# Will this change to a Trainium2 kernel pass its check?

The kernel runs 3 model parts in a row (ast, sdxl, stablelm) on the 8 cores of one Trainium2 chip. It is written with Tile and Bass and kept as a source tree under src/, which a build step joins into one file. The check builds it, runs it in the instruction-level simulator with the race detector on, and compares the outputs with a reference. The source before the change passes.

## The change

~~~diff
--- a/src/common/arena.py
+++ b/src/common/arena.py
@@ -2,7 +2,7 @@
 BANK = 2048
 RINGS = {
     "one": (0, 1, 2, 3, 4, 5, 6, 7),
-    "scores": (0, 2, 4), "turned": (6,), "mixed": (7,),
+    "scores": (0, 2), "turned": (4, 5), "mixed": (6, 7),
     "second": (4, 5),
     "spare": (0, 1, 2, 3),
     "cross": (0, 1, 2), "cross_turned": (4, 5), "cross_mixed": (6, 7),
--- a/src/common/attend.py
+++ b/src/common/attend.py
@@ -9,8 +9,9 @@
     def __init__(self, env, split, keys, values, outs):
         mem, self.env, self.split, self.keys, self.values, self.outs = env.mem, env, split, keys, values, outs
         self.n, self.groups = split.units, split.full + 1
-        self.scores = [mem.bank([P, 2, 512], F32, ring="scores") for _ in range(3)]
-        self.flipped, self.acc = mem.bank([P, 512], F32, ring="turned"), mem.bank([P, 512], F32, ring="mixed")
+        self.scores = [mem.bank([P, 2, 512], F32, ring="scores") for _ in range(2)]
+        self.flips = [mem.bank([P, 512], F32, ring="turned") for _ in range(2)]
+        self.accs = [mem.bank([P, 512], F32, ring="mixed") for _ in range(2)]
         self.p = [mem.tile("p", [P, TILES, P], BF16) for _ in range(4)]
         self.tops = [mem.tile("top", [P, 1], F32) for _ in range(4)]
         self.sums, self.invs = ([mem.tile(name, [P, TILES], F32) for _ in range(self.groups)] for name in ("sums", "inv"))
@@ -21,9 +22,9 @@
         if (name, u) in self.marks:
             self.s.need(engine, self.marks[name, u])
     def score(self, u):
-        nc, s, g = self.env.nc, self.scores[u % 3], u // TILES
+        nc, s, g = self.env.nc, self.scores[u % 2], u // TILES
         rows, keys = (slice(0, P), self.keys[0]) if g < 2 else (slice(0, HEAD), self.keys[1])
-        self.need(nc.tensor, "weighed", u - 3)
+        self.need(nc.tensor, "weighed", u - 2)
         for j in range(2):
             last = nc.tensor.matmul(
                 s[:, j, :KEYS], lhsT=self.env.units[rows, u].rearrange("p r j -> p (r j)"),
@@ -33,35 +34,35 @@
     def top(self, u):
         nc = self.env.nc
         self.need(nc.vector, "scored", u)
-        self.did("topped", u, nc.vector.tensor_reduce(out=self.tops[u % 4][:], in_=self.scores[u % 3][:, :, :KEYS], axis=AXIS.XY, op=ALU.max, negate=True), self.s.dve)
+        self.did("topped", u, nc.vector.tensor_reduce(out=self.tops[u % 4][:], in_=self.scores[u % 2][:, :, :KEYS], axis=AXIS.XY, op=ALU.max, negate=True), self.s.dve)
     def weigh(self, u):
-        nc, s, p, (g, i) = self.env.nc, self.scores[u % 3], self.p[u % 4], divmod(u, TILES)
+        nc, s, p, (g, i) = self.env.nc, self.scores[u % 2], self.p[u % 4], divmod(u, TILES)
         self.need(nc.scalar, "topped", u)
         self.did("weighed", u, nc.scalar.activation(
             p[:].rearrange("q (b i) t -> q b (i t)", b=2), s[:, :, :KEYS],
             ACT.Exp, bias=self.tops[u % 4][:], accum_out=self.sums[g][:, i : i + 1]), self.s.act)
         self.s.act.touch(s, p, self.tops[u % 4], self.sums[g])
-    def turned(self):
-        return self.flipped[:].bitcast(BF16)[:, : TILES * P].rearrange("p (i t) -> p i t", t=P)
+    def turned(self, u):
+        return self.flips[u % 2][:].bitcast(BF16)[:, : TILES * P].rearrange("p (i t) -> p i t", t=P)
     def flip(self, u):
-        nc, bank = self.env.nc, self.flipped
-        self.need(nc.tensor, "emptied", u - 1)
+        nc, bank = self.env.nc, self.flips[u % 2]
+        self.need(nc.tensor, "emptied", u - 2)
         self.need(nc.tensor, "weighed", u)
         for i in range(TILES):
-            last = nc.tensor.transpose(self.turned()[:, i, :], self.p[u % 4][:, i, :], self.env.ident[:])
+            last = nc.tensor.transpose(self.turned(u)[:, i, :], self.p[u % 4][:, i, :], self.env.ident[:])
         self.did("flipped", u, last, self.s.pe)
         self.s.pe.touch(bank, self.p[u % 4], self.env.ident)
     def empty(self, u, act):
         if (u % 5 in ON_ACT) == act:
             steps, engine = (self.s.act, self.env.nc.scalar) if act else (self.s.dve, self.env.nc.vector)
             self.need(engine, "flipped", u)
-            self.did("emptied", u, self.env.copy(self.env.wide[u % 3][:], self.turned(), "act" if act else "dve"), steps)
-            steps.touch(self.flipped, self.env.wide[u % 3])
+            self.did("emptied", u, self.env.copy(self.env.wide[u % 3][:], self.turned(u), "act" if act else "dve"), steps)
+            steps.touch(self.flips[u % 2], self.env.wide[u % 3])
     def mix_in(self, u):
         nc, (g, i) = self.env.nc, divmod(u, TILES)
-        acc, values = self.acc, self.values
+        acc, values = self.accs[g % 2], self.values
         if i == 0:
-            self.need(nc.tensor, "left", g - 1)
+            self.need(nc.tensor, "left", g - 2)
         self.need(nc.tensor, "emptied", u)
         for t in range(TILES):
             last = nc.tensor.matmul(acc[:, i * HEAD : (i + 1) * HEAD], lhsT=self.env.wide[u % 3][:, t, :], rhs=values[:, t, g * HEAD : (g + 1) * HEAD], start=t == 0, stop=t == TILES - 1)
@@ -77,8 +78,8 @@
         self.need(nc.vector, "inverse", g)
         tile = self.outs[0 if full else 1]
         out = tile[:, :, g * HEAD : (g + 1) * HEAD] if full else tile[:]
-        self.did("left", g, nc.vector.tensor_tensor(out, self.acc[:, : n * HEAD].rearrange("q (h e) -> q h e", e=HEAD), inv[:, :n].unsqueeze(2).to_broadcast([P, n, HEAD]), op=ALU.mult), self.s.dve)
-        self.s.dve.touch(self.acc, inv, self.sums[g], tile)
+        self.did("left", g, nc.vector.tensor_tensor(out, self.accs[g % 2][:, : n * HEAD].rearrange("q (h e) -> q h e", e=HEAD), inv[:, :n].unsqueeze(2).to_broadcast([P, n, HEAD]), op=ALU.mult), self.s.dve)
+        self.s.dve.touch(self.accs[g % 2], inv, self.sums[g], tile)
     def section(self, first, last):
         with Section(self.env, "attend", ("pe", "act", "dve")) as self.s:
             pipeline([
--- a/src/common/spreadffn.py
+++ b/src/common/spreadffn.py
@@ -1,7 +1,6 @@
 from src.common.env import ACT, ALU, BF16, CORES, F32, P, TOK
 from src.common.order import pipeline
 from src.common.section import Section
-from src.common.warm import keep_warm
 HALVES, THIRD = ((0, 3), (3, 6)), ((0, 2), (2, 6))
 TILES = CORES * TOK // P
 DEPTH = 4
@@ -61,8 +60,6 @@
         env.net.scatter(got[b], part[:], "R (S j) i d -> S (i j) R d", j=16)
     def total(b):
         n0, n1 = blocks[b]
-        if b == len(blocks) - 1:
-            keep_warm(env, 4)
         ps = mem.bank([TOK, n1 - n0], F32)
         row.add(ps[:], n0, n1)
         for r in range(CORES):
--- a/src/sdxl/ffn.py
+++ b/src/sdxl/ffn.py
@@ -10,7 +10,7 @@
     w_down = env.stream.load(env.ins["sdxl_w_down"], DOWN_CUTS, run=1)
     loads()
     hT = env.mem.tile("hT", [P, 6, KT, 16], BF16)
-    norm.to_features(env, x, D, stats, EPS, lambda: cols["g_m"], lambda: cols["b_m"], hT[:].rearrange("p i k t -> p k i t"), busy=11)
+    norm.to_features(env, x, D, stats, EPS, lambda: cols["g_m"], lambda: cols["b_m"], hT[:].rearrange("p i k t -> p k i t"), busy=10)
     acttables.use(env, acttables.GELU)
     landed, arrival = spreadffn.share(env, hT, KT, PLACES, spreadffn.THIRD)
     env.stream.hold_for(arrival)
--- a/src/stablelm/attention.py
+++ b/src/stablelm/attention.py
@@ -128,7 +128,7 @@
         part = env.net.region(("r0a", "r0b", "r1a")[i], CORES * PAIRS * (n1 - n0)).rearrange("p (r f) -> p r f", r=CORES)
         env.net.gather(part, units.own[i][:].rearrange("p m t -> p (m t)"), "R p f -> S p R f")
         mixed.append(part.rearrange("p r (m t) -> p r m t", t=n1 - n0))
+    keep_warm(env, 4)
     for i in range(len(TILES)):
-        keep_warm(env, 3)
         out(i, mixed[i])
 
--- a/src/stablelm/enter.py
+++ b/src/stablelm/enter.py
@@ -13,7 +13,7 @@
             half = env.net.region(("r2a", "r2b")[g], CORES * HALF * OWN).rearrange("p (r f) -> p r f", r=CORES)
             arrivals.append(env.net.gather(half, zT[:, g * HALF : (g + 1) * HALF, :].rearrange("p k t -> p (k t)"), "R p f -> S p R f", arrivals[0] if g else None))
             halves.append(half.rearrange("p r (k t) -> p r k t", t=OWN))
-    norm.turned(env, x, SRC, stats, EPS, finish, busy=10)
+    norm.turned(env, x, SRC, stats, EPS, finish, busy=9)
     nc.gpsimd.tensor_copy(x[:, SRC:], x[:, : D - SRC])
     slices = env.net.region("r1b", D, rows=TOK).rearrange("p (r c) -> p r c", r=CORES)
     env.net.scatter(slices, x[:], "R p (S c) -> S p R c", arrivals[1])
~~~

## Review

The diff reshapes the PSUM rings in arena.py and the waits in attend.py, where scores go from three two-bank tiles to two and flips and accs become two tiles each. This read opens src/common/attend.py from the top: which engine stands behind each wait?

~~~text
$ cat -n src/common/attend.py | sed -n '1,80p'
1	from src.common.env import ACT, ALU, AXIS, BF16, CORES, F32, HEAD, P, TOK
2	from src.common.headsplit import HALF, TILES
3	from src.common.order import pipeline
4	from src.common.section import Section
5	from src.common.warm import keep_warm
6	KEYS = CORES * TOK // 2
7	ON_ACT = (1, 3)
8	class Units:
9	    def __init__(self, env, split, keys, values, outs):
10	        mem, self.env, self.split, self.keys, self.values, self.outs = env.mem, env, split, keys, values, outs
11	        self.n, self.groups = split.units, split.full + 1
12	        self.scores = [mem.bank([P, 2, 512], F32, ring="scores") for _ in range(3)]
13	        self.flipped, self.acc = mem.bank([P, 512], F32, ring="turned"), mem.bank([P, 512], F32, ring="mixed")
14	        self.p = [mem.tile("p", [P, TILES, P], BF16) for _ in range(4)]
15	        self.tops = [mem.tile("top", [P, 1], F32) for _ in range(4)]
16	        self.sums, self.invs = ([mem.tile(name, [P, TILES], F32) for _ in range(self.groups)] for name in ("sums", "inv"))
17	        self.marks = {}
18	    def did(self, name, u, instruction, steps):
19	        self.marks[name, u] = steps.mark(instruction)
20	    def need(self, engine, name, u):
21	        if (name, u) in self.marks:
22	            self.s.need(engine, self.marks[name, u])
23	    def score(self, u):
24	        nc, s, g = self.env.nc, self.scores[u % 3], u // TILES
25	        rows, keys = (slice(0, P), self.keys[0]) if g < 2 else (slice(0, HEAD), self.keys[1])
26	        self.need(nc.tensor, "weighed", u - 3)
27	        for j in range(2):
28	            last = nc.tensor.matmul(
29	                s[:, j, :KEYS], lhsT=self.env.units[rows, u].rearrange("p r j -> p (r j)"),
30	                rhs=keys[rows].rearrange("p i t -> p (i t)")[:, KEYS * j : KEYS * (j + 1)], start=True, stop=True)
31	        self.did("scored", u, last, self.s.pe)
32	        self.s.pe.touch(self.env.units, keys)
33	    def top(self, u):
34	        nc = self.env.nc
35	        self.need(nc.vector, "scored", u)
36	        self.did("topped", u, nc.vector.tensor_reduce(out=self.tops[u % 4][:], in_=self.scores[u % 3][:, :, :KEYS], axis=AXIS.XY, op=ALU.max, negate=True), self.s.dve)
37	    def weigh(self, u):
38	        nc, s, p, (g, i) = self.env.nc, self.scores[u % 3], self.p[u % 4], divmod(u, TILES)
39	        self.need(nc.scalar, "topped", u)
40	        self.did("weighed", u, nc.scalar.activation(
41	            p[:].rearrange("q (b i) t -> q b (i t)", b=2), s[:, :, :KEYS],
42	            ACT.Exp, bias=self.tops[u % 4][:], accum_out=self.sums[g][:, i : i + 1]), self.s.act)
43	        self.s.act.touch(s, p, self.tops[u % 4], self.sums[g])
44	    def turned(self):
45	        return self.flipped[:].bitcast(BF16)[:, : TILES * P].rearrange("p (i t) -> p i t", t=P)
46	    def flip(self, u):
47	        nc, bank = self.env.nc, self.flipped
48	        self.need(nc.tensor, "emptied", u - 1)
49	        self.need(nc.tensor, "weighed", u)
50	        for i in range(TILES):
51	            last = nc.tensor.transpose(self.turned()[:, i, :], self.p[u % 4][:, i, :], self.env.ident[:])
52	        self.did("flipped", u, last, self.s.pe)
53	        self.s.pe.touch(bank, self.p[u % 4], self.env.ident)
54	    def empty(self, u, act):
55	        if (u % 5 in ON_ACT) == act:
56	            steps, engine = (self.s.act, self.env.nc.scalar) if act else (self.s.dve, self.env.nc.vector)
57	            self.need(engine, "flipped", u)
58	            self.did("emptied", u, self.env.copy(self.env.wide[u % 3][:], self.turned(), "act" if act else "dve"), steps)
59	            steps.touch(self.flipped, self.env.wide[u % 3])
60	    def mix_in(self, u):
61	        nc, (g, i) = self.env.nc, divmod(u, TILES)
62	        acc, values = self.acc, self.values
63	        if i == 0:
64	            self.need(nc.tensor, "left", g - 1)
65	        self.need(nc.tensor, "emptied", u)
66	        for t in range(TILES):
67	            last = nc.tensor.matmul(acc[:, i * HEAD : (i + 1) * HEAD], lhsT=self.env.wide[u % 3][:, t, :], rhs=values[:, t, g * HEAD : (g + 1) * HEAD], start=t == 0, stop=t == TILES - 1)
68	        self.did("mixed", u, last, self.s.pe)
69	        self.s.pe.touch(acc, self.env.wide[u % 3], values)
70	        if i == TILES - 1 or u == self.n - 1:
71	            self.leave(g, u, i + 1)
72	    def leave(self, g, u, n):
73	        nc, inv, full = self.env.nc, self.invs[g], g < self.split.full
74	        self.need(nc.vector, "weighed", u)
75	        self.did("inverse", g, nc.vector.reciprocal(inv[:, :n], self.sums[g][:, :n]), self.s.dve)
76	        self.need(nc.vector, "mixed", u)
77	        self.need(nc.vector, "inverse", g)
78	        tile = self.outs[0 if full else 1]
79	        out = tile[:, :, g * HEAD : (g + 1) * HEAD] if full else tile[:]
80	        self.did("left", g, nc.vector.tensor_tensor(out, self.acc[:, : n * HEAD].rearrange("q (h e) -> q h e", e=HEAD), inv[:, :n].unsqueeze(2).to_broadcast([P, n, HEAD]), op=ALU.mult), self.s.dve)
~~~

The lines show the waits before the change: score on weighed u-3, flip on emptied u-1 and weighed u, top, weigh and empty on the previous stage alone; the diff makes the first two distances u-2. The pipeline order lies below line 80. The hazards are wide[u % 3] and p[u % 4] reuse, shared banks and marks across sections. Which order does the section method give the stages?

~~~text
$ cat -n src/common/attend.py | sed -n '80,130p'
80	        self.did("left", g, nc.vector.tensor_tensor(out, self.acc[:, : n * HEAD].rearrange("q (h e) -> q h e", e=HEAD), inv[:, :n].unsqueeze(2).to_broadcast([P, n, HEAD]), op=ALU.mult), self.s.dve)
81	        self.s.dve.touch(self.acc, inv, self.sums[g], tile)
82	    def section(self, first, last):
83	        with Section(self.env, "attend", ("pe", "act", "dve")) as self.s:
84	            pipeline([
85	                (self.score, 0), (self.flip, 2), (lambda u: self.empty(u, True), 2), (self.top, 0), (self.weigh, 0),
86	                (lambda u: self.empty(u, False), 2), (self.mix_in, 3)], self.n, range(first, last))
87	    def run(self, between):
88	        self.section(0, 2)
89	        between()
90	        self.section(2, self.n + 3)
91	def turned_out(env, out, ps, bias, engine):
92	    if bias is None:
93	        return env.copy(out, ps, engine)
94	    return env.nc.vector.tensor_tensor(out, ps, bias.unsqueeze(2).to_broadcast([P, out.shape[1], TOK]), op=ALU.add)
95	def turn_full(env, mixed, out, bias):
96	    n = mixed.shape[1] * mixed.shape[2] // P
97	    flat = mixed.rearrange("t r d -> t (r d)")
98	    for g, k0 in enumerate(range(0, n, 4)):
99	        ps = env.mem.bank([P, 4, TOK], BF16)
100	        for k in range(4):
101	            env.nc.tensor.transpose(ps[:, k, :], flat[:, (k0 + k) * P : (k0 + k + 1) * P], env.ident[:TOK, :TOK])
102	        turned_out(env, out[:, k0 : k0 + 4], ps[:], None if bias is None else bias[:, k0 : k0 + 4], ("dve", "act")[g])
103	def turn_shared(env, mixed, out, bias):
104	    ps = env.mem.bank([P, 2, TOK], BF16)
105	    for r in range(CORES):
106	        q, a, s = r // 4, r // 2 % 2, r % 2
107	        env.nc.tensor.transpose(ps[HEAD * a : HEAD * (a + 1), q, HALF * s : HALF * (s + 1)], mixed[:, r, :], env.ident[:HALF, :HALF])
108	    turned_out(env, out, ps[:], bias, "dve")
109	def turn(env, x, out):
110	    nc, mem = env.nc, env.mem
111	    kt, t = out.shape[1], x.shape[0]
112	    keep_warm(env, 3)
113	    half = kt // 2
114	    banks = [mem.bank([P, half, t], BF16) for _ in range(2)]
115	    for k in range(kt):
116	        nc.tensor.transpose(banks[k // half][:, k % half, :], x[:, k::kt], env.ident[:t, :t])
117	    keep_warm(env, 3)
118	    for g, ps in enumerate(banks):
119	        env.copy(out[:, g * half : (g + 1) * half], ps[:], ("dve", "act")[g])
~~~

Lines 84-86 give per step: score k, flip k-2, empty k-2 if on ACT, top k, weigh k, empty k-2 if on DVE, mix_in k-3, in list order; line 88 runs steps 0 and 1, that is score, top and weigh of units 0 and 1, then between() runs before step 2. Section comes from src/common/section.py by line 4. How does Section order need, mark and touch, and what holds at its end?

~~~text
$ cat -n src/common/section.py | sed -n '1,75p'
1	class Steps:
2	    def __init__(self, env, name):
3	        self.env, self.sem, self.count, self.released, self.touched = env, env.semaphore(name), 0, {}, {}
4	    def did(self, instruction):
5	        instruction.then_inc(self.sem, 1)
6	        self.count += 1
7	        return self.count
8	    def mark(self, instruction):
9	        return self, self.did(instruction)
10	    def wait(self, engine, step):
11	        engine.wait_ge(self.sem, step)
12	    def touch(self, *tiles):
13	        self.touched.update({id(tile): (tile, self.count) for tile in tiles})
14	    def release(self, *tiles, at=None):
15	        self.released.setdefault((self.sem, at or self.count), []).extend(tile[:] for tile in tiles)
16	class Section:
17	    def __init__(self, env, name, engines):
18	        self.env, self.name, self.done = env, name, {}
19	        self.steps = {e: Steps(env, e) for e in engines}
20	        for engine, steps in self.steps.items():
21	            setattr(self, engine, steps)
22	    def need(self, engine, mark):
23	        steps, step = mark
24	        if steps in self.steps.values():
25	            steps.wait(engine, step)
26	    def __enter__(self):
27	        self.critical = self.env.tc.tile_critical(name=self.name, done=self.done)
28	        self.critical.__enter__()
29	        return self
30	    def __exit__(self, *error):
31	        for steps in self.steps.values():
32	            for tile, step in steps.touched.values():
33	                steps.release(tile, at=step)
34	            for key, tiles in steps.released.items():
35	                self.done.setdefault(key, []).extend(tiles)
36	            self.done.setdefault((steps.sem, steps.count), [])
37	        return self.critical.__exit__(*error)
~~~

Section.need, lines 22-25, waits solely for marks of the same section, so units 0 and 1, marked in the first section, give no wait to score(2) or flip(0) in the second; what orders those is not in these lines. The diff moves banks 4 and 5 to turned while second keeps them. How does src/common/arena.py place banks and hand them on?

~~~text
$ cat -n src/common/arena.py | sed -n '1,80p'
1	ALIGN = 64
2	BANK = 2048
3	RINGS = {
4	    "one": (0, 1, 2, 3, 4, 5, 6, 7),
5	    "scores": (0, 2, 4), "turned": (6,), "mixed": (7,),
6	    "second": (4, 5),
7	    "spare": (0, 1, 2, 3),
8	    "cross": (0, 1, 2), "cross_turned": (4, 5), "cross_mixed": (6, 7),
9	    "lm_product": (0, 1, 2, 3, 4, 5), "lm_turn": (6, 7),
10	    "lm_scores": (0, 1), "lm_turned": (2, 3), "lm_mixed": (4, 5), "lm_out": (6, 7),
11	}
12	def place(buffers, stages, late):
13	    at = {name: i for i, name in enumerate(stages)}
14	    placed, offsets, ends = [], {}, []
15	    is_late = lambda key: at[buffers[key][2]] >= at[late]
16	    for key in sorted(buffers, key=lambda key: (is_late(key), -buffers[key][0])):
17	        if is_late(key) and not ends:
18	            ends.append(max(o + n for o, n, _, _ in placed))
19	        size, copies, first, last = buffers[key]
20	        size = -(-size // ALIGN) * ALIGN
21	        born, dies = at[first], at[last]
22	        assert born <= dies, key
23	        offsets[key] = []
24	        for _ in range(copies):
25	            taken = sorted((o, o + n) for o, n, b, d in placed if b <= dies and born <= d)
26	            spot = 0
27	            for lo, hi in taken:
28	                if spot + size <= lo:
29	                    break
30	                spot = max(spot, hi)
31	            placed.append((spot, size, born, dies))
32	            offsets[key].append(spot)
33	    return offsets, ends[0], max(o + n for o, n, _, _ in placed)
34	class Arena:
35	    def __init__(self, stack, tc, buffers, stages, late):
36	        self.offsets, self.early_end, self.late_end = place(buffers, stages, late)
37	        self.limits = {key: entry[0] for key, entry in buffers.items()}
38	        self.turn, self.ring_turn = dict.fromkeys(self.offsets, 0), dict.fromkeys(RINGS, 0)
39	        self.scope = ""
40	        self.pool = stack.enter_context(tc.sbuf_pool(name="arena", bufs=1))
41	        self.psum = stack.enter_context(tc.psum_pool(name="banks", bufs=1))
42	    def tile(self, name, shape, dtype):
43	        key = (self.scope, name) if (self.scope, name) in self.offsets else ("", name)
44	        size = 4 if "32" in str(dtype) else 2
45	        for n in shape[1:]:
46	            size *= n
47	        assert size <= self.limits[key], (key, size, self.limits[key])
48	        spots = self.offsets[key]
49	        self.turn[key] += 1
50	        return self.pool.tile(shape, dtype, name=name, offset=spots[(self.turn[key] - 1) % len(spots)])
51	    def bank_at(self, shape, dtype, place):
52	        return self.psum.tile(shape, dtype, name="bank%d" % place, offset=BANK * place)
53	    def bank(self, shape, dtype, ring="one"):
54	        places = RINGS[ring]
55	        self.ring_turn[ring] += 1
56	        return self.psum.tile(shape, dtype, name=ring, offset=BANK * places[(self.ring_turn[ring] - 1) % len(places)])
~~~

The diff rewrites scores, turned and mixed; second and spare, left as they are, sit on banks 0 to 5, which Units uses too. Which lines of src/ take a bank on a named ring, build Units or call run?

~~~text
$ grep -rnE 'ring=|Units\(|\.run\(|def keep_warm|"second"|"spare"' src
src/main.py:10:        schedule.run(stack, tc, ins, outs)
src/sdxl/self_attention.py:12:    x, stats = selfattention.run(
src/sdxl/layer.py:17:        x, stats, w_cq = self_attention.run(env, x, stats, own, self.source, cols, rows["b_o"], at_queries)
src/sdxl/layer.py:18:        x, stats = cross_attention.run(env, x, stats, w_cq, self.source, cols, rows["b_co"])
src/sdxl/layer.py:19:        return ffn.run(env, x, stats, cols, rows["b_down"], out, *next_layer)
src/sdxl/memory.py:18:            ps = self.env.mem.bank([P, 8, P], BF16, ring="spare")
src/sdxl/memory.py:23:        ps, own = self.env.mem.bank([P, MINE], F32, ring="spare"), self.env.mem.tile("own_c" + name, [P, MINE], BF16)
src/sdxl/memory.py:33:            ps = self.env.mem.bank([P, PAIRS // 2, P], BF16, ring="spare")
src/schedule.py:49:    stats = sdxl.run(
src/schedule.py:58:    lm.run(y1, stats, send_y1)
src/common/warm.py:2:def keep_warm(env, n, ring="one"):
src/common/warm.py:3:    ps = env.mem.bank([P, 512], F32, ring=ring)
src/common/arena.py:6:    "second": (4, 5),
src/common/arena.py:7:    "spare": (0, 1, 2, 3),
src/common/arena.py:53:    def bank(self, shape, dtype, ring="one"):
src/common/project.py:7:def columns_out(env, w, xT, kt, m0, m1, bank=None, ring="one"):
src/common/project.py:9:    bank = bank or env.mem.bank([P, 512], F32, ring=ring)
src/common/selfattention.py:26:        heads.run(s)
src/common/selfattention.py:31:    attend.Units(env, split, heads.keys, heads.values, mixed).run(between)
src/common/crossattend.py:9:        s[g] = mem.bank([TOK, GROUP, P], F32, ring="cross")
src/common/crossattend.py:20:        turned, pT[g] = mem.bank([P, GROUP, TOK], BF16, ring="cross_turned"), mem.tile("pT4", [P, GROUP, TOK], BF16)
src/common/crossattend.py:25:        n, h0, acc = size(g), GROUP * g, mem.bank([TOK, GROUP * (HEAD + 1)], F32, ring="cross_mixed")
src/common/attend.py:12:        self.scores = [mem.bank([P, 2, 512], F32, ring="scores") for _ in range(3)]
src/common/attend.py:13:        self.flipped, self.acc = mem.bank([P, 512], F32, ring="turned"), mem.bank([P, 512], F32, ring="mixed")
src/common/qkv.py:5:    ps, _ = project.columns_out(env, w, hT, kt, g * half, (g + 1) * half, ring=("one", "second")[g])
src/ast/layer.py:45:        return attention.run(self.env, self.i, x, stats, self.early, self.late, self.rows, self.bias, waiting)
src/ast/layer.py:48:        return ffn.run(self.env, self.i, x, stats, weights, self.late, self.rows, out, again)
src/ast/attention.py:13:    x, stats = selfattention.run(
src/stablelm/layer.py:32:        halves, slices, arrival = enter.run(env, x, stats)
src/stablelm/layer.py:37:        outs = qkv.Projections(env, self.folded.tile, halves, self.folded.bias, t).run()
src/stablelm/layer.py:39:        attention.run(env, *outs, t, Output(env, self.w_o, slices, t).tile)
src/stablelm/attention.py:125:    units, mixed = Units(env, qT, kT, v, tables), []
src/stablelm/attention.py:126:    units.run()
src/stablelm/out.py:9:        n, ps = n1 - n0, mem.bank([P, MINE], F32, ring="lm_out")
~~~

arena.py lines 51-56 place banks by fixed offset with a turn per ring, and the grep shows attend.py as the user of scores, turned and mixed, qkv.py line 5 of second, memory.py of spare. selfattention.py line 31 passes keys, values and between. What do between and heads do while Units is live?

~~~text
$ cat -n src/common/selfattention.py | sed -n '1,50p'
1	import concourse.bass as bass
2	from src.common import attend, residual, spreadffn
3	from src.common.env import BF16, F32, HEAD, P, TOK
4	from src.common.headsplit import HALVES, TILES, Back
5	from src.common.ownheads import Projections
6	from src.common.section import Section
7	from src.common.warm import keep_warm
8	def load(env, split, kt, q, k, v):
9	    columns = split.columns(env.pid)
10	    part = lambda w, i: w[:, bass.ds(*columns[i])]
11	    if split.full == 1:
12	        parts = {"k": [part(k, 0), part(k, 1)], "q": [part(q, 0), part(q, 1)]}
13	    else:
14	        parts = {"k": [part(k, 0)], "q": [part(q, 0)], "m": [part(k, 1), part(q, 1)]}
15	    return env.stream.load_own(kt, parts | {"v": [part(v, 0), part(v, 1)]})
16	def run(env, split, hT, x, kt, own, weights, out, row, busy, bias=None, bias_v=None, loads=(), waiting=None):
17	    halves, arrival = spreadffn.share(env, hT, kt, HALVES, spreadffn.HALVES)
18	    env.stream.hold_for(arrival)
19	    for function in loads:
20	        function()
21	    if waiting:
22	        waiting()
23	    keep_warm(env, busy)
24	    heads = Projections(env, split, halves, [env.net.tiles[r] for r in HALVES], kt, own, bias)
25	    with Section(env, "project", ("pe", "act", "dve")) as s:
26	        heads.run(s)
27	    mixed = [env.mem.tile("full", [P, TILES, split.own], BF16), env.mem.tile("shared", [P, TILES // 2, HEAD], BF16)]
28	    def between():
29	        with Section(env, "values", ("pe", "act", "dve") if split.full == 2 else ("pe", "dve")) as s:
30	            heads.finish(s)
31	    attend.Units(env, split, heads.keys, heads.values, mixed).run(between)
32	    back = Back(env, split)
33	    for name, tile in zip(("full", "shared"), mixed):
34	        arrival = back.send(name, tile)
35	    env.stream.hold_for(arrival)
36	    keep_warm(env, 6)
37	    mixT, n = env.mem.tile("mixT", [P, kt, TOK], BF16), split.full_tiles
38	    bias_v = (bias_v()[:, :n], bias_v()[:, n:]) if bias_v else (None, None)
39	    attend.turn_full(env, back.landed["full"], mixT[:, :n], bias_v[0])
40	    turn_rest = lambda: attend.turn_shared(env, back.landed["shared"], mixT[:, n:], bias_v[1])
41	    return residual.add_product(env, x, row, weights["o"], mixT, kt, kt * P, out, steps=((0, n, None), (n, kt, turn_rest)))
~~~

selfattention.py lines 24-31 show heads.finish in a section named values that runs between the two attend sections, with Projections imported from ownheads.py at line 5. Units makes its bank tiles before that. Which banks does Projections hold?

~~~text
$ cat -n src/common/ownheads.py | sed -n '1,80p'
1	from src.common.env import ACT, ALU, BF16, CORES, F32, HEAD, P
2	from src.common.headsplit import THIRDS, TILES
3	BANKS = ((0, 1, 2), (6, 7, 3))
4	VALUES = (4, 5)
5	class Projections:
6	    def __init__(self, env, split, halves, tiles, kt, w, bias=None):
7	        mem, self.env, self.split, self.halves, self.tiles, self.kt, self.w, self.bias = env.mem, env, split, halves, tiles, kt, w, bias
8	        self.wide = split.full == 2
9	        keys = lambda: mem.tile("kT", [P, TILES, CORES * 16], BF16)
10	        self.keys = [keys(), keys()] if self.wide else [keys()]
11	        self.values = mem.tile("values", [P, TILES, split.width], BF16)
12	        self.flat = [mem.tile("flat", [P, THIRDS, kt, P], BF16) for _ in range(2)]
13	        self.kept = mem.tile("kept", [P, THIRDS, P], F32)
14	        bank = lambda n: mem.bank_at([P, 512], F32, n)
15	        self.banks = [(bank(k), bank(q), bank(m) if self.wide else None) for k, q, m in BANKS]
16	        both, self.emptied = [bank(n) for n in VALUES], {}
17	        self.of_values = [both, both] if self.wide else [both[:1], both[1:]]
18	    def columns(self, a, name, bank):
19	        for k in range(self.kt):
20	            last = self.env.nc.tensor.matmul(bank[:, : THIRDS * P].rearrange("p (i t) -> p i t", i=THIRDS), lhsT=self.w.at(name, k), rhs=self.halves[a][:, k], start=k == 0, stop=k == self.kt - 1)
21	        self.s.pe.did(last)
22	        self.s.pe.touch(bank, self.tiles[a], self.w.slot)
23	        return bank[:, : THIRDS * P].rearrange("p (i t) -> p i t", i=THIRDS)
24	    def out(self, engine, function, bank, *tiles):
25	        steps, of = (self.s.act, self.env.nc.scalar) if engine == "act" else (self.s.dve, self.env.nc.vector)
26	        self.s.pe.wait(of, self.s.pe.count)
27	        steps.did(function(of))
28	        steps.touch(bank, *tiles)
29	    def scaled(self, out, in_, engine, bias):
30	        if engine == "act":
31	            return lambda e: e.activation(out, in_, ACT.Identity, scale=0.125, bias=bias) if bias is not None else e.mul(out, in_, 0.125)
32	        if bias is None:
33	            return lambda e: e.tensor_scalar(out, in_, 0.125, None, op0=ALU.mult)
34	        return lambda e: e.tensor_scalar(out, in_, 0.125, bias, op0=ALU.mult, op1=ALU.add)
35	    def pick(self, a, bank, ps, rows, out):
36	        env, mine = self.env, self.env.mine[rows, a : a + 1]
37	        bias = self.bias["q"][rows] if self.bias else None
38	        extra = [self.bias.tile] if self.bias else []
39	        if a == 0:
40	            self.out("act", lambda e: e.activation(self.kept[rows], ps[rows], ACT.Identity, scale=mine, **({"bias": bias} if bias is not None else {})), bank, self.kept, env.mine, *extra)
41	            self.kept_at = self.s.act.count
42	        else:
43	            self.s.act.wait(env.nc.vector, self.kept_at)
44	            self.out("dve", lambda e: e.scalar_tensor_tensor(out, ps[rows], mine, self.kept[rows], op0=ALU.mult, op1=ALU.add), bank, self.kept, env.mine, env.units)
45	    def copy_flat(self, a):
46	        src = self.halves[a].rearrange("p k i r t -> p i k r t").rearrange("p i k r t -> p (i k) r t")
47	        self.s.dve.did(self.env.nc.vector.tensor_copy(self.flat[a][:].rearrange("p i k (r t) -> p (i k) r t", r=CORES), src))
48	        self.s.dve.touch(self.flat[a], self.tiles[a])
49	        return self.s.dve.count
50	    def half(self, a):
51	        env, (bank_k, bank_q, bank_m), at = self.env, self.banks[a], slice(THIRDS * a, THIRDS * (a + 1))
52	        low, high, units = slice(0, HEAD), slice(HEAD, P), env.units[:].rearrange("p u r j -> p u (r j)")
53	        bias = lambda name, rows: self.bias[name][rows] if self.bias else None
54	        extra = [self.bias.tile] if self.bias else []
55	        self.copied = self.s, self.copy_flat(a)
56	        ps = self.columns(a, "k", bank_k)
57	        if self.bias:
58	            self.out("act", lambda e: e.activation(self.keys[0][:, at], ps, ACT.Identity, bias=self.bias["k"]), bank_k, self.keys[0], *extra)
59	        else:
60	            self.out("act", lambda e: e.copy(self.keys[0][:, at], ps), bank_k, self.keys[0])
61	        ps = self.columns(a, "q", bank_q)
62	        self.out("dve", self.scaled(units[low, at], ps[low], "dve", bias("q", low)), bank_q, env.units, *extra)
63	        if self.wide:
64	            high_at = slice(TILES + at.start, TILES + at.stop)
65	            self.out("act", self.scaled(units[high, high_at], ps[high], "act", None), bank_q, env.units)
66	            ps = self.columns(a, "m", bank_m)
67	            self.out("act", lambda e: e.copy(self.keys[1][low, at], ps[low]), bank_m, self.keys[1])
68	            self.pick(a, bank_m, ps, high, units[low, 2 * TILES : 2 * TILES + THIRDS])
69	        else:
70	            self.pick(a, bank_q, ps, high, units[high, TILES : TILES + THIRDS])
71	    def values_of(self, a):
72	        env, at, (section, step) = self.env, slice(THIRDS * a, THIRDS * (a + 1)), self.copied
73	        if section is self.s:
74	            self.s.dve.wait(env.nc.tensor, step)
75	        per_bank, width = 2 if self.wide else 3, self.split.width
76	        for b, bank in enumerate(self.of_values[a]):
77	            thirds = range(per_bank * b, min(per_bank * (b + 1), THIRDS))
78	            if id(bank) in self.emptied:
79	                self.s.need(env.nc.tensor, self.emptied[id(bank)])
80	            for n, i in enumerate(thirds):
~~~

ownheads.py lines 4 and 16 hold bank_at tiles on 4 and 5 for values, made before Units; the bank used by finish lies past line 80, still unshown. The removed keep_warm calls also shift the turn of ring one. Which lines take banks, warm, or use columns_out?

~~~text
$ grep -rnE 'mem\.bank\(|bank_at\(|\bbank\(|keep_warm\(|columns_out\(|def finish|def run\(self|values_of|busy|\.emptied' src
src/sdxl/self_attention.py:13:        env, SPLIT, hT, x, KT, own, weights, mem.tile("x_self", [TOK, D], F32), row, busy=24, loads=(load,), waiting=waiting)
src/sdxl/layer.py:13:    def run(self, x, stats, out, at_queries, next_layer):
src/sdxl/memory.py:18:            ps = self.env.mem.bank([P, 8, P], BF16, ring="spare")
src/sdxl/memory.py:23:        ps, own = self.env.mem.bank([P, MINE], F32, ring="spare"), self.env.mem.tile("own_c" + name, [P, MINE], BF16)
src/sdxl/memory.py:33:            ps = self.env.mem.bank([P, PAIRS // 2, P], BF16, ring="spare")
src/sdxl/ffn.py:13:    norm.to_features(env, x, D, stats, EPS, lambda: cols["g_m"], lambda: cols["b_m"], hT[:].rearrange("p i k t -> p k i t"), busy=11)
src/sdxl/ffn.py:19:    keep_warm(env, ARRIVAL)
src/sdxl/cross_attention.py:8:    norm.to_features(env, x, D, stats, EPS, lambda: cols["g_c"], lambda: cols["b_c"], hT, busy=0, work=source.make)
src/common/norm.py:15:    def finish(self, eps):
src/common/norm.py:23:def turned(env, x, d, stats, eps, finish, busy=8, work=None):
src/common/norm.py:31:    keep_warm(env, busy)
src/common/norm.py:32:    banks = [mem.bank([P, -(-kt // 2), t], BF16) for _ in range(2)]
src/common/norm.py:37:def to_features(env, x, d, stats, eps, gain, bias, out, busy=8, work=None):
src/common/norm.py:38:    def finish(k, ps):
src/common/norm.py:46:    turned(env, x, d, stats, eps, finish, busy, work)
src/common/warm.py:2:def keep_warm(env, n, ring="one"):
src/common/warm.py:3:    ps = env.mem.bank([P, 512], F32, ring=ring)
src/common/arena.py:51:    def bank_at(self, shape, dtype, place):
src/common/arena.py:53:    def bank(self, shape, dtype, ring="one"):
src/common/spreadffn.py:18:    banks = [[mem.bank([P, 512], F32) for _ in weights] for _ in range(DEPTH)]
src/common/spreadffn.py:47:        part, banks = mem.tile("part", [P, TILES, n1 - n0], BF16), [mem.bank([P, n1 - n0], F32) for _ in range(TILES)]
src/common/spreadffn.py:65:            keep_warm(env, 4)
src/common/spreadffn.py:66:        ps = mem.bank([TOK, n1 - n0], F32)
src/common/stream.py:14:    def finished(self, column):
src/common/project.py:7:def columns_out(env, w, xT, kt, m0, m1, bank=None, ring="one"):
src/common/project.py:9:    bank = bank or env.mem.bank([P, 512], F32, ring=ring)
src/common/project.py:16:    banks = [env.mem.bank([TOK, n1 - n0], F32) for n0, n1 in columns]
src/common/selfattention.py:16:def run(env, split, hT, x, kt, own, weights, out, row, busy, bias=None, bias_v=None, loads=(), waiting=None):
src/common/selfattention.py:23:    keep_warm(env, busy)
src/common/selfattention.py:36:    keep_warm(env, 6)
src/common/vectors.py:24:    def finish(self):
src/common/vectors.py:30:            turned = self.env.mem.bank([P, m], BF16)
src/common/ownheads.py:14:        bank = lambda n: mem.bank_at([P, 512], F32, n)
src/common/ownheads.py:15:        self.banks = [(bank(k), bank(q), bank(m) if self.wide else None) for k, q, m in BANKS]
src/common/ownheads.py:16:        both, self.emptied = [bank(n) for n in VALUES], {}
src/common/ownheads.py:71:    def values_of(self, a):
src/common/ownheads.py:78:            if id(bank) in self.emptied:
src/common/ownheads.py:79:                self.s.need(env.nc.tensor, self.emptied[id(bank)])
src/common/ownheads.py:88:            self.emptied[id(bank)] = (self.s.act, self.s.act.count) if b else (self.s.dve, self.s.dve.count)
src/common/ownheads.py:89:    def run(self, s):
(77 lines in all)
~~~

ownheads.py continues with the values matmuls, the copies out and the run and finish methods. Which banks does finish write and read?

~~~text
$ cat -n src/common/ownheads.py | sed -n '71,125p'
71	    def values_of(self, a):
72	        env, at, (section, step) = self.env, slice(THIRDS * a, THIRDS * (a + 1)), self.copied
73	        if section is self.s:
74	            self.s.dve.wait(env.nc.tensor, step)
75	        per_bank, width = 2 if self.wide else 3, self.split.width
76	        for b, bank in enumerate(self.of_values[a]):
77	            thirds = range(per_bank * b, min(per_bank * (b + 1), THIRDS))
78	            if id(bank) in self.emptied:
79	                self.s.need(env.nc.tensor, self.emptied[id(bank)])
80	            for n, i in enumerate(thirds):
81	                for k in range(self.kt):
82	                    last = env.nc.tensor.matmul(bank[:, n * width : (n + 1) * width], lhsT=self.flat[a][:, i, k, :], rhs=self.w.at("v", k), start=k == 0, stop=k == self.kt - 1)
83	            self.s.pe.did(last)
84	            self.s.pe.touch(bank, self.flat[a], self.w.slot)
85	            out = self.values[:, at.start + thirds.start : at.start + thirds.stop, :]
86	            in_ = bank[:, : len(thirds) * width].rearrange("p (i d) -> p i d", d=width)
87	            self.out("dve" if b == 0 else "act", lambda e: env.copy(out, in_, "dve" if b == 0 else "act"), bank, self.values)
88	            self.emptied[id(bank)] = (self.s.act, self.s.act.count) if b else (self.s.dve, self.s.dve.count)
89	    def run(self, s):
90	        self.s = s
91	        self.half(0)
92	        self.values_of(0)
93	        self.half(1)
94	    def finish(self, s):
95	        self.s = s
96	        self.values_of(1)
~~~

ownheads.py lines 76-88 and 94-96 show finish writes and empties banks from (4, 5) after Units has made its flips tiles there; the old third scores tile covered both banks too, and the grep printed only part of its 77 lines. Section ends through tile_critical. Where does the library define tile_critical and its done argument?

~~~text
$ grep -rnE 'def tile_critical|done: |done=|critical.*(wait|order|release|depend)|(wait|order|release|depend).*critical' lib/concourse
(library or docs, not printed)
~~~

The grep pointed to lib/concourse/tile_rust.pyi, where tile_critical is declared with its done argument. Between sections, score(2) and flip(0) get no wait on units 0 and 1 from Section.need. How is done declared, and which engines does the entry wait for?

~~~text
$ cat -n lib/concourse/tile_rust.pyi | sed -n '845,922p'
(library or docs, not printed)
~~~

tile_rust.pyi lines 849-855 declare done and do not show which engines the entry waits for. Dropping the spreadffn keep_warm shifts ring one, and cross_attention.py line 8 passes work=source.make, whose banks come from ring spare, on banks 0 to 3. In norm.turned, are ring one banks live across work?

~~~text
$ cat -n src/common/norm.py | sed -n '13,47p'
13	            self.add(x[:, c * d // n : (c + 1) * d // n])
14	        return self
15	    def finish(self, eps):
16	        env, nc = self.env, self.env.nc
17	        mv = env.mem.tile("mv", [self.t, 2], F32)
18	        nc.vector.bn_aggr(mv[:], self.tile[:, : self.n, :])
19	        rstd = env.mem.tile("rstd", [self.t, 1], F32)
20	        nc.scalar.activation(rstd[:], mv[:, 1:2], ACT.Ln, bias=env.epsilon(eps, self.t))
21	        nc.scalar.activation(rstd[:], rstd[:], ACT.Exp, scale=-0.5)
22	        return mv[:, 0:1], rstd[:]
23	def turned(env, x, d, stats, eps, finish, busy=8, work=None):
24	    nc, mem = env.nc, env.mem
25	    mean, rstd = stats.finish(eps)
26	    kt, t = d // P, x.shape[0]
27	    z = mem.tile("z", [t, d], BF16)
28	    nc.vector.tensor_scalar(z[:], x[:, :d], mean, rstd, op0=ALU.subtract, op1=ALU.mult)
29	    if work:
30	        work()
31	    keep_warm(env, busy)
32	    banks = [mem.bank([P, -(-kt // 2), t], BF16) for _ in range(2)]
33	    for k in range(kt):
34	        nc.tensor.transpose(banks[k % 2][:, k // 2, :], z[:, k::kt], env.ident[:t, :t])
35	    for k in range(kt):
36	        finish(k, banks[k % 2][:, k // 2, :])
37	def to_features(env, x, d, stats, eps, gain, bias, out, busy=8, work=None):
38	    def finish(k, ps):
39	        g, b = gain()[:, k : k + 1], bias()[:, k : k + 1]
40	        if len(out.shape) == 4:
41	            ps = ps.rearrange("p (a t) -> p a t", a=out.shape[2])
42	        if k % 2:
43	            env.nc.scalar.activation(out[:, k], ps, ACT.Identity, scale=g, bias=b)
44	        else:
45	            env.nc.vector.tensor_scalar(out[:, k], ps, g, b, op0=ALU.mult, op1=ALU.add)
46	    turned(env, x, d, stats, eps, finish, busy, work)
~~~

By norm.py lines 29-36, work() ends its emission before line 32 takes the two ring one banks, so none of those is live across the spare banks. Still unread are tile_critical's entry, warm.py's body, the spreadffn body and stablelm's out; these stay open. Does the check on the changed kernel agree with a pass?

## Verdict

1. Change: scores shrink to two pairs (banks 0-3), flips take 4 and 5, accs 6 and 7; waits become u-2, u-2, g-2; one warming call goes, two busy counts fall by one, and in stablelm one call of 4 before the loop replaces a call of 3 in each turn.
2. Scores: score(u) waits for weighed u-2, which waited for topped (attend.py 33-43). Flips: flip(u) waits for emptied u-2. Accs: mix_in waits for left g-2. Each distance equals its buffer count, closing these overwrites within a section.
3. wide[u % 3]: step u puts mix_in(u-3) on PE; flip(u) follows at step u+2, and empty(u) waits for it (lines 57, 84-86). p[u % 4]: flip(u-4) precedes score(u) on PE, and weigh(u) follows through topped. Both close.
4. Cycles: need waits only on marks already made in the emitted order (lines 18-22, 84-86); none found.
5. Heaviest risk: Section.need drops marks of another section (section.py 22-25), so score(2) now overwrites unit 0's bank without its own wait; previously score(3) did so likewise. weigh touches s, released through done (lines 43, 31-36). The entry wait was not read: open, likely ordered.
6. finish uses value banks 4 and 5 in the wide split, bank 5 alone otherwise (ownheads.py 4, 16-17, 76-96), after Units allocated flips there. Flip(0) comes at step 2, in the section after finish. The copies touch these banks; whether the entry orders them is open, likely sound.
7. Warm removal shifts ring one. norm.py 29-36 closes work; other users remain open, likely harmless.

Forecast: passes.

## The check

~~~text
tile_stack_ast_sdxl_stablelm.py: 45 modules, 1754 lines
Relative error of output 0 in the simulator: 3.851e-03
Relative error of output 1 in the simulator: 4.680e-03
Relative error of output 2 in the simulator: 4.831e-03
1 passed
~~~

## What the pass rests on

The check answered yes: the changed kernel passed with relative errors 3.851e-03, 4.680e-03 and 4.831e-03, which does not show why. The choice falls on the wait of score in the diff, weighed u - 2, since two score tiles now alternate. Does setting its distance back to three leave weigh(u-2) unordered with score(u)?

The wait on weighed u - 2 lets PE overwrite scores[u % 2] after ACT has read it in weigh(u-2). With u - 3, PE reaches score(u) after flip(u-3) and mix_in(u-4). Those need weighed u-3 and emptied u-4; neither implies weigh(u-2), because empty(u-4) precedes weigh(u-2) where it runs on ACT, and where it runs on DVE it waits for flipped u-4, not for weigh(u-2). From u = 5 on, both marks lie in the second section. The matmul write and the Exp read of one PSUM tile should race.

~~~diff
--- a/src/common/attend.py
+++ b/src/common/attend.py
@@ -24,7 +24,7 @@
     def score(self, u):
         nc, s, g = self.env.nc, self.scores[u % 2], u // TILES
         rows, keys = (slice(0, P), self.keys[0]) if g < 2 else (slice(0, HEAD), self.keys[1])
-        self.need(nc.tensor, "weighed", u - 2)
+        self.need(nc.tensor, "weighed", u - 3)
         for j in range(2):
             last = nc.tensor.matmul(
                 s[:, j, :KEYS], lhsT=self.env.units[rows, u].rearrange("p r j -> p (r j)"),
~~~

Data race: the race detector likely reports RaceCondition on a PSUM scores tile, between a PE matmul of score(u) and the ACT activation of weigh(u-2) in attend.py.

~~~text
tile_stack_ast_sdxl_stablelm.py: 45 modules, 1754 lines
E   concourse.bass_interp.WorkerRaceCondition: Worker process crashed during simulation: 1 (exit code 1), 2 (exit code 1), 3 (exit code 1), 4 (exit code 1), 5 (exit code 1), 6 (exit code 1), 7 (exit code 1), 8 (exit code 1)
E   Worker 1 raised bass_rust.PsumBankConflict: PSUM bank conflict (core 0): PE WRITE(scores_368) and the earlier Activation READ(scores_368) both use PSUM bank 0, partitions 0-31, and nothing orders them: the earlier instruction is Activation instruction #17 and engine PE is only synchronized with Activation instructions through #16. Two engines may not access one 2048-byte PSUM bank within the same 32-partition quadrant at the same time, reads included and whether or not their bytes overlap (here partitions 0-127 on Activation and 0-127 on PE): the bank is one single-ported RAM per partition and the hardware does not arbitrate. On trn2 the NEFF runs to completion and NRT reports TRAINIUM_NC_ERROR_TYPE_PSUM_COLLISION (NRT_EXEC_COMPLETED_WITH_ERR, code 1004), a colliding read can return corrupted data and a colliding Activation or DVE write is mostly dropped; measured for every pairing of a PE write, an Activation read or write and a DVE read or write in one block, clean across quadrants and across banks. Order the two with a semaphore wait, or put them on different banks. (neuron-cc
E   Prior Instruction I-441 : ACT Activation wait:S[steps_act]>=5 out=[dt.bfloat16@p_376_set:[[768, 128], [1, 768]], dt.float32@sums_382_set+2:[[6, 128], [1, 1]]] in=[dt.float32@scores_368_set:[[1024, 128], [512, 2], [1, 384]], dt.float32@top_380_set:[[1, 128], [1, 1]], 1, 0] func=ActivationFunctionType.Exp  update:S[steps_act]++1 layer=timed_kernel
E   Current Instruction I-465 :  PE Matmult out=[dt.float32@scores_368_set:[[1024, 128], [1, 384]]] in=[dt.bfloat16@kT_279_set:[[768, 128], [1, 384]], dt.bfloat16@units_260_set+512:[[1920, 128], [1, 128]]] start_tensor_calc=True stop_tensor_calc=True tile_size=(128, 128) tile_position=(0, 0)  layer=timed_kernel
E   Prior READ AP: PhysicalAccessPattern(ap=[[1024, 128], [512, 2], [1, 384]], offset=0, dtype=dt.float32, dynamic_ap_info=None, memref='scores_368', memsetref='scores_368_set', shape_register=None, bass_ap=None)
E   Current WRITE AP: PhysicalAccessPattern(ap=[[1024, 128], [1, 384]], offset=0, dtype=dt.float32, dynamic_ap_info=None, memref='scores_368', memsetref='scores_368_set', shape_register=None, bass_ap=None)
E   Prior Instruction Traceback:
E     File "test_sim_stack_ast_sdxl_stablelm.py", line 1161, in test_tile_stack_ast_sdxl_stablelm
E       _rtest()
E     File "test_sim_stack_ast_sdxl_stablelm.py", line 867, in test_tile_stack_ast_sdxl_stablelm
E       _ret = tile_stack_ast_sdxl_stablelm_kernel(tc, ins, outs)
E     File "src/main.py:10, in tile_stack_ast_sdxl_stablelm_kernel
E       schedule__run(stack, tc, ins, outs)
E     File "src/schedule.py:30, in schedule__run
E       x, stats, weights = asts[0].attention(x, stats, waiting=lambda: common_consts__build_late(env))
E     File "src/ast/layer.py:45, in attention
E       return ast_attention__run(self.env, self.i, x, stats, self.early, self.late, self.rows, self.bias, waiting)
E     File "src/ast/attention.py:13, in ast_attention__run
E       x, stats = common_selfattention__run(
E     File "src/common/selfattention.py:31, in common_selfattention__run
E       common_attend__Units(env, split, heads.keys, heads.values, mixed).run(between)
E     File "src/common/attend.py:91, in run
E       self.section(2, self.n + 3)
E     File "src/common/attend.py:85, in section
E       common_order__pipeline([
E     File "src/common/order.py:11, in common_order__pipeline
E       step(tick - delay)
E     File "src/common/attend.py:41, in weigh
E       self.did("weighed", u, nc.scalar.activation(
E   Current Instruction Traceback:
E     File "test_sim_stack_ast_sdxl_stablelm.py", line 1161, in test_tile_stack_ast_sdxl_stablelm
E       _rtest()
E     File "test_sim_stack_ast_sdxl_stablelm.py", line 867, in test_tile_stack_ast_sdxl_stablelm
E       _ret = tile_stack_ast_sdxl_stablelm_kernel(tc, ins, outs)
E     File "src/main.py:10, in tile_stack_ast_sdxl_stablelm_kernel
E       schedule__run(stack, tc, ins, outs)
E     File "src/schedule.py:30, in schedule__run
E       x, stats, weights = asts[0].attention(x, stats, waiting=lambda: common_consts__build_late(env))
E     File "src/ast/layer.py:45, in attention
E       return ast_attention__run(self.env, self.i, x, stats, self.early, self.late, self.rows, self.bias, waiting)
...
E       step(tick - delay)
E     File "src/common/attend.py:29, in score
E       last = nc.tensor.matmul(
E   (The other workers' errors are in this exception's `raised`, and on stderr.)
1 failed
~~~

## Why

In src/common/attend.py, score(u) writes scores[u % 2] on PE, and weigh(u-2) reads that tile on ACT. In the passing version the wait for weighed u-2 orders them from unit 4 on; for units 2 and 3 Section.need drops it. With that distance alone set to u-3, worker 1 raised PsumBankConflict on scores_368: the matmul of score(4) (units offset 512) against the Exp of weigh(2), Activation #17, with PE synchronized through #16. Here weighed 1, marked in the first section, gave no wait. The runs do not isolate later units, flips, accs, the order between sections or the warming calls.

The try forecast RaceCondition; the run raised PsumBankConflict.

Score held with a wait distance equal to the number of scores tiles, three before the change and two after, and failed with two tiles and distance three.

Read before the verdict: src/common/attend.py:1-80, src/common/attend.py:80-130, src/common/section.py:1-75, src/common/arena.py:1-80, src/common/selfattention.py:1-50, src/common/ownheads.py:1-80, src/common/ownheads.py:71-125, lib/concourse/tile_rust.pyi:845-922, src/common/norm.py:13-47.
